# Will this change to a Trainium2 kernel pass its check?

The kernel runs 3 model parts in a row (gte, moonl, ernie) on the 8 cores of one Trainium2 chip. It is written with Tile and Bass and kept as a source tree under src/, which a build step joins into one file. The check builds it, runs it in the instruction-level simulator with the race detector on, and compares the outputs with a reference. The source before the change passes.

## The change

~~~diff
--- a/src/common/exchange.py
+++ b/src/common/exchange.py
@@ -14,12 +14,13 @@
         peer = get_hbm_peer(arm.pa)
         k.nc.gpsimd.remote_dma(dst, src, remote_sem=arrived, local_sem=sent, pid=peer.peer_pid, routing_id=peer.peer_routing_id,
                                dma_engine_mask=peer.peer_dma_mask)
-def to_die(k, dst, src, x, arrived, sent):
+def to_die(k, moves, sent):
     for arm in k.nc.gpsimd.switch_core_id(n=ARMS):
-        peer = PhysicalAddress.from_phys(logical_to_physical_core_id(arm.logical ^ x))
-        mask = get_dma_mask_from_physical(arm.pa.phys, peer.phys)
-        assert mask == 0xFFFF, (arm.logical, x, mask)
-        k.nc.gpsimd.remote_dma(dst, src, remote_sem=arrived, local_sem=sent, pid=peer.pnc, routing_id=peer.rid, dma_engine_mask=mask)
+        for x, dst, src, arrived in moves:
+            peer = PhysicalAddress.from_phys(logical_to_physical_core_id(arm.logical ^ x))
+            mask = get_dma_mask_from_physical(arm.pa.phys, peer.phys)
+            assert mask == 0xFFFF, (arm.logical, x, mask)
+            k.nc.gpsimd.remote_dma(dst, src, remote_sem=arrived, local_sem=sent, pid=peer.pnc, routing_id=peer.rid, dma_engine_mask=mask)
 def route_to_first(arm):
     first = PhysicalAddress.from_phys(logical_to_physical_core_id(arm.logical - arm.logical % 8))
     return first, get_dma_mask_from_physical(arm.pa.phys, first.phys)
--- a/src/ernie/keys.py
+++ b/src/ernie/keys.py
@@ -1,36 +1,26 @@
 from src.common.stream import landed
 GROUPS = [list(range(g, min(g + 4, 66))) for g in range(0, 66, 4)]
-FIRST, SECOND = range(0, 10), range(10, 17)
 def bank(k, g):
     return k.bank.f32(4 + g % 4, 128 * len(GROUPS[g]))
-def pe(k, groups):
+def pe(k):
     pe, e, s = k.nc.tensor, k.e, k.s
     landed(k, pe, "kc")
-    for g in groups:
+    pe.wait_ge(s.lx, 1)
+    pe.wait_ge(s.lz, 1)
+    pe.wait_ge(s.rw, 1)
+    for g, tiles in enumerate(GROUPS):
         if g >= 4:
             pe.wait_ge(s.kev_a if g % 2 else s.kev_d, g // 2 - 1)
-        for x, n in enumerate(GROUPS[g]):
+        for x, n in enumerate(tiles):
             last = pe.matmul(bank(k, g)[:, 128 * x : 128 * x + 128], e.kc[:, n // 11, n % 11, :], k.c.id[:], start=True, stop=True)
         last.then_inc(s.kp, 1)
-def pe_first(k):
-    s = k.s
-    k.nc.tensor.wait_ge(s.lx, 1)
-    k.nc.tensor.wait_ge(s.lz, 1)
-    k.nc.tensor.wait_ge(s.rw, 1)
-    pe(k, FIRST)
-def pe_second(k):
-    s = k.s
-    k.nc.tensor.wait_ge(s.nm, 5)
-    pe(k, SECOND)
-    k.nc.tensor.wait_ge(s.kev_a, 8)
-    k.nc.tensor.wait_ge(s.kev_d, 9)
-def take(k, engine, copy, sem, groups):
-    for g in groups:
+def take(k, engine, copy, sem, parity):
+    for g in range(parity, len(GROUPS), 2):
         engine.wait_ge(k.s.kp, g + 1)
         first = GROUPS[g][0]
         copy(k.e.kT[:, first : first + len(GROUPS[g])].rearrange("p t n -> p (t n)"), bank(k, g)).then_inc(sem, 1)
-def act(k, groups):
-    take(k, k.nc.scalar, k.nc.scalar.copy, k.s.kev_a, [g for g in groups if g % 2])
-def dve(k, groups):
-    take(k, k.nc.vector, k.nc.vector.tensor_copy, k.s.kev_d, [g for g in groups if g % 2 == 0])
+def act(k):
+    take(k, k.nc.scalar, k.nc.scalar.copy, k.s.kev_a, 1)
+def dve(k):
+    take(k, k.nc.vector, k.nc.vector.tensor_copy, k.s.kev_d, 0)
 
--- a/src/gte/mlp.py
+++ b/src/gte/mlp.py
@@ -41,6 +41,6 @@
     g, s = k.g, k.s
     for x, arrived in ((1, s.xp1_1), (2, s.xp1_2), (3, s.xp1_3)):
         k.nc.gpsimd.wait_ge(s.pt, x)
-        exchange.to_die(k, g.psum[:, x - 1], g.part[:, x - 1], x, arrived, s.s_part)
+        exchange.to_die(k, [(x, g.psum[:, x - 1], g.part[:, x - 1], arrived)], s.s_part)
     norms.ln_pool(k, 1, 0, g.c[:], g.xg[:], col(k, "gte_g_m"))
 
--- a/src/gte/oproj.py
+++ b/src/gte/oproj.py
@@ -51,6 +51,5 @@
     g, s = k.g, k.s
     norms.ln_pool(k, 0, 0, g.c[:], g.xg[:], col(k, "gte_g_a"))
     k.nc.gpsimd.wait_ge(s.no, 1)
-    for x in range(1, 4):
-        exchange.to_die(k, g.x1T[:, x], g.x1T[:, 0], x, s.xx1, s.s_x1)
+    exchange.to_die(k, [(x, g.x1T[:, x], g.x1T[:, 0], s.xx1) for x in range(1, 4)], s.s_x1)
 
--- a/src/moonl/mlp.py
+++ b/src/moonl/mlp.py
@@ -34,7 +34,7 @@
     s = k.s
     for x, arrived in ((1, s.xp2_1), (2, s.xp2_2), (3, s.xp2_3)):
         k.nc.gpsimd.wait_ge(s.pt, 3 + x)
-        exchange.to_die(k, k.m.mrecv[:, x - 1], k.m.mpart[:, x - 1], x, arrived, s.s_mpart)
+        exchange.to_die(k, [(x, k.m.mrecv[:, x - 1], k.m.mpart[:, x - 1], arrived)], s.s_mpart)
     k.nc.gpsimd.wait_ge(k.s.y3, 1)
     exchange.to_partner(k, k.e.x6[:, 1], k.e.x6[:, 0], k.s.xy, k.s.s_y)
 
--- a/src/moonl/oproj.py
+++ b/src/moonl/oproj.py
@@ -11,6 +11,8 @@
     pe, m, s = k.nc.tensor, k.m, k.s
     landed(k, pe, "mwo")
     pe.wait_ge(s.dg, 16)
+    pe.wait_ge(s.nm, 5)
+    warm.keep(k, 6, 5)
     pe.wait_ge(s.xm, GOT)
     for r in range(8):
         last = pe.transpose(k.bank.bf(6, 512)[:, 64 * r : 64 * r + 64], m.mixR[:, r, :], k.c.id[:64, :64])
@@ -40,6 +42,5 @@
     rms_dve(k, 2, 1, m.xg2[:], m.rs2[:], m.h2[:, 0])
 def pool(k):
     k.nc.gpsimd.wait_ge(k.s.no, 5)
-    for x in range(1, 4):
-        exchange.to_die(k, k.m.h2[:, x], k.m.h2[:, 0], x, k.s.xx2, k.s.s_h2)
+    exchange.to_die(k, [(x, k.m.h2[:, x], k.m.h2[:, 0], k.s.xx2) for x in range(1, 4)], k.s.s_h2)
 
--- a/src/schedule.py
+++ b/src/schedule.py
@@ -100,10 +100,9 @@
     m_inp.pe(k)
     m_proj.pe(k)
     g_rows.pe(k)
-    e_keys.pe_first(k)
+    e_keys.pe(k)
     m_lift.pe(k)
     m_attn.pe(k, k.ma)
-    e_keys.pe_second(k)
     m_oproj.pe(k)
     m_mlp.pe(k)
     m_rows.pe(k)
@@ -123,10 +122,9 @@
     g_mlp.act(k)
     m_inp.act(k)
     m_proj.act(k)
-    e_keys.act(k, e_keys.FIRST)
+    e_keys.act(k)
     m_lift.act(k)
     attention.act(k, k.ma)
-    e_keys.act(k, e_keys.SECOND)
     m_oproj.act(k)
     m_mlp.act(k)
     m_rows.act(k)
@@ -146,10 +144,9 @@
     m_inp.dve(k)
     m_proj.dve(k)
     g_rows.dve(k)
-    e_keys.dve(k, e_keys.FIRST)
+    e_keys.dve(k)
     m_lift.dve(k)
     attention.dve(k, k.ma)
-    e_keys.dve(k, e_keys.SECOND)
     m_oproj.dve(k)
     m_mlp.dve(k)
     m_rows.dve(k)
~~~

## Review

The diff moves the second part of the ernie key groups, 10 to 16, ahead of m_lift and m_attn, where groups 0 to 9 already stand; all use banks 4 to 7 through bank(k, g). In src/schedule.py, where the last hunks sit, what stands before and after e_keys on each engine?

~~~text
$ cat -n src/schedule.py | sed -n '85,164p'
85	    k.nc.tensor.wait_ge(k.s.ones, 1)
86	    warm.keep(k, 6, 7)
87	    g_turn.pe(k, (0, 1, 2))
88	    g_turn.pe_biases(k)
89	    g_qkv.pe(k, 0)
90	    g_turn.pe(k, (3, 4))
91	    g_turn.pe_tables(k)
92	    g_qkv.pe(k, 1)
93	    g_qkv.pe(k, 2)
94	    g_qkv.pe_values(k)
95	    g_attn.pe(k, k.ga)
96	    g_turn.pe_own(k)
97	    params.pe(k)
98	    g_oproj.pe(k)
99	    g_mlp.pe(k)
100	    m_inp.pe(k)
101	    m_proj.pe(k)
102	    g_rows.pe(k)
103	    e_keys.pe_first(k)
104	    m_lift.pe(k)
105	    m_attn.pe(k, k.ma)
106	    e_keys.pe_second(k)
107	    m_oproj.pe(k)
108	    m_mlp.pe(k)
109	    m_rows.pe(k)
110	    e_qkv.pe(k)
111	    e_attn.pe(k)
112	    e_oproj.pe(k)
113	    e_mlp.pe(k)
114	    e_mlp.finish_pe(k)
115	def act(k):
116	    consts.act_loads(k)
117	    k.nc.scalar.preload_act_table_set("natural_log_exp_and_others")
118	    g_turn.act(k)
119	    g_qkv.act(k)
120	    attention.act(k, k.ga)
121	    g_turn.act_own(k)
122	    g_oproj.act(k)
123	    g_mlp.act(k)
124	    m_inp.act(k)
125	    m_proj.act(k)
126	    e_keys.act(k, e_keys.FIRST)
127	    m_lift.act(k)
128	    attention.act(k, k.ma)
129	    e_keys.act(k, e_keys.SECOND)
130	    m_oproj.act(k)
131	    m_mlp.act(k)
132	    m_rows.act(k)
133	    e_qkv.act(k)
134	    e_attn.act(k)
135	    e_oproj.act(k)
136	    e_mlp.act(k)
137	    e_mlp.finish_act(k)
138	def dve(k):
139	    k.pid_dve = k.nc.vector.partition_id()
140	    g_turn.dve(k)
141	    g_qkv.dve(k)
142	    attention.dve(k, k.ga)
143	    params.dve(k)
144	    g_oproj.dve(k)
145	    g_mlp.dve(k)
146	    m_inp.dve(k)
147	    m_proj.dve(k)
148	    g_rows.dve(k)
149	    e_keys.dve(k, e_keys.FIRST)
150	    m_lift.dve(k)
151	    attention.dve(k, k.ma)
152	    e_keys.dve(k, e_keys.SECOND)
153	    m_oproj.dve(k)
154	    m_mlp.dve(k)
155	    m_rows.dve(k)
156	    e_qkv.dve(k)
157	    m_rows.dve_land(k)
158	    e_attn.dve(k)
159	    e_oproj.dve(k)
160	    e_mlp.dve(k)
161	    e_mlp.finish_dve(k)
162	def run(tc, ins, outs):
163	    nc = tc.nc
164	    k = SimpleNamespace(tc=tc, nc=nc, ins=ins, outs=outs, s=sems.make(tc), bank=arena.Banks(nc), tables=consts.tables(nc))
~~~

Lines 103 to 106 show m_lift and m_attn between the two key parts; bank and semaphore homes were not shown beyond arena.Banks and sems.make. The diff counts kp, kev_a, kev_d and fills kT from kc: where is each of these names, the warm.keep helper and the bank calls used?

~~~text
$ grep -rnE '\b(kp|kev_a|kev_d|kT|kc|nm)\b|warm\.keep|def keep|bank\.(f32|bf)\(4|class Banks|to_die' src
src/gte/turn.py:26:        warm.keep(k, WARM[n], 5)
src/gte/turn.py:31:        last = pe.transpose(k.bank.bf(4, 2, at=2 * part), k.c.b_rows[:, 128 * part : 128 * part + 128], k.c.id[:2, :2])
src/gte/turn.py:68:    nc.vector.tensor_copy(c.qkb[:], k.bank.bf(4, 4)).then_inc(s.par, 1)
src/gte/mlp.py:22:    warm.keep(k, 6, 1)
src/gte/mlp.py:38:    norms.ln_dve_sum(k, 1, tiles(k.bank.f32(4, 480)), tiles(g.u[:]), g.zb[:], g.z[:])
src/gte/mlp.py:44:        exchange.to_die(k, g.psum[:, x - 1], g.part[:, x - 1], x, arrived, s.s_part)
src/gte/attn.py:18:        return k.bank.f32(4 + (5 * h + i) % 2, 320)
src/gte/attn.py:45:    k.nc.gpsimd.wait_ge(k.s.nm, 3)
src/gte/oproj.py:13:    warm.keep(k, 6, 5)
src/gte/oproj.py:22:    warm.keep(k, 2, 5)
src/gte/oproj.py:30:    warm.keep(k, 7, 5)
src/gte/oproj.py:55:        exchange.to_die(k, g.x1T[:, x], g.x1T[:, 0], x, s.xx1, s.s_x1)
src/ernie/mlp.py:27:    act.activation(e.eact[:], k.bank.f32(4, 72), ACT.Silu).then_inc(s.eh, 1)
src/ernie/attn.py:11:    pe.wait_ge(s.kev_d, 9)
src/ernie/attn.py:12:    pe.wait_ge(s.kev_a, 8)
src/ernie/attn.py:20:                last = pe.matmul(bank(k, part)[:, t, 8 * j : 8 * j + 8], e.kT[:, 11 * j + first + t, :], e.eq6[:, 0:8, j], start=t == 0 and j == 0, stop=t == n - 1 and j == SEQ - 1)
src/ernie/plan.py:6:KEYS = stack(W0, W1, ("kc", (P, 6, 11, 128), BF), ("ewg", (P, 8, 384), BF))
src/ernie/plan.py:7:CACHE = stack(W3, W3 + 34 * KB, ("kT", (P, 66, 128), BF), ("vc", (P, 6, 11, 128), BF))
src/ernie/loads.py:9:    return cache(k, "kc", k.e.kc, "ernie_k_past")
src/ernie/oproj.py:23:        last = pe.transpose(k.bank.bf(4, 1024, rows=(0, 3))[:, t * 128 : t * 128 + 128], e.eh2[:, t, :], k.c.id[:])
src/ernie/oproj.py:50:    dve.tensor_copy(e.hrow[:], k.bank.bf(4, 1024, rows=(0, 3))).then_inc(s.er3, 1)
src/ernie/keys.py:5:    return k.bank.f32(4 + g % 4, 128 * len(GROUPS[g]))
src/ernie/keys.py:8:    landed(k, pe, "kc")
src/ernie/keys.py:11:            pe.wait_ge(s.kev_a if g % 2 else s.kev_d, g // 2 - 1)
src/ernie/keys.py:13:            last = pe.matmul(bank(k, g)[:, 128 * x : 128 * x + 128], e.kc[:, n // 11, n % 11, :], k.c.id[:], start=True, stop=True)
src/ernie/keys.py:14:        last.then_inc(s.kp, 1)
src/ernie/keys.py:23:    k.nc.tensor.wait_ge(s.nm, 5)
src/ernie/keys.py:25:    k.nc.tensor.wait_ge(s.kev_a, 8)
src/ernie/keys.py:26:    k.nc.tensor.wait_ge(s.kev_d, 9)
src/ernie/keys.py:29:        engine.wait_ge(k.s.kp, g + 1)
src/ernie/keys.py:31:        copy(k.e.kT[:, first : first + len(GROUPS[g])].rearrange("p t n -> p (t n)"), bank(k, g)).then_inc(sem, 1)
src/ernie/keys.py:33:    take(k, k.nc.scalar, k.nc.scalar.copy, k.s.kev_a, [g for g in groups if g % 2])
src/ernie/keys.py:35:    take(k, k.nc.vector, k.nc.vector.tensor_copy, k.s.kev_d, [g for g in groups if g % 2 == 0])
src/moonl/proj.py:53:    pk = k.bank.f32(4, 32, rows=(0, 64))
src/moonl/mlp.py:31:    dve.tensor_tensor(x6[:, 0], first(k.bank.f32(4, 512)), first(m.mu[:]), op=ALU.add).then_inc(s.y3, 1)
src/moonl/mlp.py:32:    dve.tensor_tensor(m.y1T[:].rearrange("p t n -> p (t n)"), k.bank.f32(4, 512), m.mu[:], op=ALU.add).then_inc(s.y1, 1)
src/moonl/mlp.py:37:        exchange.to_die(k, k.m.mrecv[:, x - 1], k.m.mpart[:, x - 1], x, arrived, s.s_mpart)
src/moonl/attn.py:10:        return k.bank.f32(4 + b % 2, 512 - 128 * b)
src/moonl/attn.py:47:    k.nc.gpsimd.wait_ge(k.s.nm, 5)
src/moonl/inp.py:21:    warm.keep(k, 5, 7)
(57 lines in all)
~~~

The grep showed src/ernie/attn.py lines 11 and 12 wait for kev counts, while the diff drops the tensor-engine waits after group 16; kT lies in the W3 stack of src/ernie/plan.py. One hazard is that bank(k, g), banks 4 to 7, is rewritten before the copies leave it. Line 10 of src/moonl/attn.py names banks 4 and 5: what orders those writes?

~~~text
$ cat -n src/moonl/attn.py | sed -n '1,60p'
1	from types import SimpleNamespace
2	from src.common import attention, exchange
3	from src.common.exchange import SENT
4	from src.moonl.config import BLOCKS, SCALE
5	def describe(k):
6	    nc, m = k.nc, k.m
7	    def bank_m(n):
8	        return k.bank.f32(n % 4, 128 * (n % 4 + 1))
9	    def bank_t(h, b):
10	        return k.bank.f32(4 + b % 2, 512 - 128 * b)
11	    def scores(n):
12	        h, b = divmod(n, 4)
13	        keys = 128 * (b + 1)
14	        nc.tensor.matmul(bank_m(n), m.mq[:, h, 128 * b : keys], m.mk[:, h, 0:keys], start=True, stop=False)
15	        return nc.tensor.matmul(bank_m(n)[:, 128 * b :], k.c.id[:], k.c.mask[:], start=False, stop=True)
16	    def scores_t(h, b):
17	        st = bank_t(h, b)
18	        nc.tensor.matmul(st, m.mk[:, h, 128 * b : 128 * b + 128], m.mq[:, h, 128 * b :], start=True, stop=False)
19	        nc.tensor.matmul(st[:, 0:128], k.c.mask[:], k.c.id[:], start=False, stop=False)
20	        diag = m.mdiag[:, 4 * h + b : 4 * h + 4].rearrange("p n q -> p (n q)")
21	        return nc.tensor.matmul(st, k.c.ones[:], diag, start=False, stop=True)
22	    def bank_v(h):
23	        return k.bank.f32(6 + h, 260).rearrange("p (b d) -> p b d", d=65)
24	    def weights(h, b):
25	        n = 512 - 128 * b
26	        return [(m.mpT[:, h, b, :n], slice(0, n))]
27	    def values(h, b):
28	        for qb in range(b, BLOCKS):
29	            last = nc.tensor.matmul(bank_v(h)[:, qb], m.mpT[:, h, b, 128 * (qb - b) : 128 * (qb - b) + 128], m.mv[:, b, h, :], start=b == 0 and qb == 0, stop=b == BLOCKS - 1)
30	        return last
31	    def normal(h):
32	        return m.mix[:, :, 64 * h : 64 * h + 64], bank_v(h)[:, :, 0:64], bank_v(h)[:, :, 64], m.mrc[:, h]
33	    return SimpleNamespace(tiles=((0, 1, 2, 3), (4, 5, 6, 7)), t=4, slots=4, m0=8, t0=15, h0=3, scores=scores, scores_t=scores_t, values=values, bank_m=bank_m, bank_t=bank_t,
34	                           weights=weights, scale=SCALE, mx=m.mmx, diag=m.mdiag, normal=normal)
35	def pe(k, a):
36	    pe, s = k.nc.tensor, k.s
37	    pe.wait_ge(s.ke, 2)
38	    pe.wait_ge(s.ko, 2)
39	    pe.wait_ge(s.qo_d, 1)
40	    pe.wait_ge(s.qo_a, 1)
41	    pe.wait_ge(s.vv, 4)
42	    pe.wait_ge(s.ones, 5)
43	    attention.pe(k, a)
44	def pool(k):
45	    m = k.m
46	    k.nc.gpsimd.wait_ge(k.s.s_lat, 4 * SENT)
47	    k.nc.gpsimd.wait_ge(k.s.nm, 5)
48	    exchange.to_all(k, m.mixR[:], m.mix[:], k.s.xm, k.s.s_mmix, "rearrange", "R (S i) b n -> S (b i) R n", i=16)
~~~

The listing of src/schedule.py has m_lift.pe at line 104, and the diff puts all key groups directly before it; its banks have not been shown. Hazard: the last copies of groups 13 to 16 may still be pending there. Which banks does the lift write, and which waits stand before them?

~~~text
$ cat -n src/moonl/lift.py | sed -n '1,60p'
1	from src.common.exchange import GOT
2	from src.common.stream import landed
3	def blocks(ap):
4	    return ap.rearrange("p (b r i) -> p b r i", b=4, r=8)
5	def from_cores(ap):
6	    return ap.rearrange("p r (b i) -> p b r i", b=4)
7	def pe(k):
8	    pe, m, s = k.nc.tensor, k.m, k.s
9	    landed(k, pe, "mlift")
10	    pe.wait_ge(s.lp, 2)
11	    for h in range(2):
12	        for t in range(2):
13	            last = pe.matmul(k.bank.f32(h, 512, rows=(0, 64)), m.lift[:, t, h, 0:64], m.latP[:, t, :], start=t == 0, stop=t == 1)
14	        last.then_inc(s.kn, 1)
15	    pe.wait_ge(s.qx, 1)
16	    for b in range(4):
17	        for t in range(2):
18	            last = pe.matmul(k.bank.f32(2, 512)[:, 128 * b : 128 * b + 128].rearrange("p (h e) -> p h e", h=2), m.latP[:, t, b * 128 : b * 128 + 128],
19	                             m.lift[:, t, :, 64:128], start=t == 0, stop=t == 1)
20	    last.then_inc(s.vp, 1)
21	def act(k):
22	    act, m, s = k.nc.scalar, k.m, k.s
23	    for h in range(2):
24	        act.wait_ge(s.kn, h + 1)
25	        act.copy(m.mk[0:64, h, :], k.bank.f32(h, 512, rows=(0, 64))).then_inc(s.ke, 1)
26	    act.wait_ge(s.xn, GOT)
27	    act.wait_ge(s.xr, GOT)
28	    act.copy(blocks(m.mq[0:96, 1]), from_cores(m.qA[:, :, 64:128])).then_inc(s.qo_a, 1)
29	def dve(k):
30	    dve, m, s = k.nc.vector, k.m, k.s
31	    dve.wait_ge(s.xl, GOT)
32	    for t in range(2):
33	        dve.tensor_copy(blocks(m.latP[:, t]), from_cores(m.latA[:, :, t])).then_inc(s.lp, 1)
34	    dve.wait_ge(s.xn, GOT)
35	    dve.wait_ge(s.xr, GOT)
36	    dve.tensor_copy(blocks(m.mq[0:96, 0]), from_cores(m.qA[:, :, 0:64])).then_inc(s.qo_d, 1)
37	    dve.wait_ge(s.vp, 4)
38	    dve.tensor_copy(m.mv[:, :, :, 0:64], k.bank.f32(2, 512).rearrange("p (b h e) -> p b h e", b=4, h=2)).then_inc(s.vv, 1)
39	def pool(k):
40	    pool, m, s = k.nc.gpsimd, k.m, k.s
41	    pool.memset(m.mv[:, :, :, 64:65], 1.0).then_inc(s.ones, 1)
42	    pool.wait_ge(s.ones, 3)
43	    for t in (m.mq, m.mk):
44	        pool.memset(t[96:128], 0.0).then_inc(s.ones, 1)
45	    pool.wait_ge(s.ones, 5)
46	    pool.wait_ge(s.xk, GOT)
47	    for h in range(2):
48	        pool.tensor_copy(blocks(m.mk[64:96, h]), from_cores(m.krA[64:96])).then_inc(s.ko, 1)
~~~

The lift lines show banks 0, 1 and 2, and src/moonl/attn.py line 37 waits for ke, which line 25 of the lift raises in scalar-engine order after the moved copies. A second hazard is memory: kT at W3 of src/ernie/plan.py is now written whole before attention. Which tiles of the other plans stack on W0, W1 and W3?

~~~text
$ grep -rnE 'stack\(|\bW[0-9] *[,=+]|KB\b' src
src/gte/plan.py:1:from src.common.arena import ACTS, ACTS_END, KB, LAND, W0, W1, W2, W3, stack
src/gte/plan.py:3:KEEP = stack(LAND, LAND + 16 * KB, ("land0", (80, 8, 768), BF), ("recv", (40, 8, 192), BF))
src/gte/plan.py:4:MLP = stack(W0, W1, ("wg", (P, 6, 768), BF), ("wu", (P, 6, 768), BF), ("wd", (P, 6, 768), BF))
src/gte/plan.py:5:WO = stack(W1, W2, ("woA", (P, 4, 768), BF), ("woB", (P, 2, 768), BF))
src/gte/plan.py:6:IN = stack(
src/gte/plan.py:7:    W2, W3,
src/gte/plan.py:11:ATT = stack(
src/gte/plan.py:16:OWN = stack(ACTS_END - 3 * KB, ACTS_END, ("xo", (80, 768), BF), ("xoT", (P, 6, 80), BF))
src/gte/plan.py:17:ACT = stack(
src/gte/plan.py:18:    ACTS + 1920, ACTS_END - 3 * KB,
src/ernie/plan.py:1:from src.common.arena import END, KB, W0, W1, W2, W3, stack
src/ernie/plan.py:5:KEEP = {**stack(LATER, LATER + 2 * KB, ("h2R", (24, 1024), BF)), **stack(LATER + 2 * KB, LATER + 5 * KB, ("parts", (P, 8, 192), BF)), **stack(LATER + 5 * KB, LATER + 6 * KB, ("x2A", (P, 8, 24), F32))}
src/ernie/plan.py:6:KEYS = stack(W0, W1, ("kc", (P, 6, 11, 128), BF), ("ewg", (P, 8, 384), BF))
src/ernie/plan.py:7:CACHE = stack(W3, W3 + 34 * KB, ("kT", (P, 66, 128), BF), ("vc", (P, 6, 11, 128), BF))
src/ernie/plan.py:8:PROJ = stack(W3 + 34 * KB, END, ("ewq", (P, 8, 1024), BF))
src/ernie/plan.py:9:SMALL = stack(W2 + 22 * KB + 512, W3, ("ewk", (P, 8, 128), BF), ("ewv", (P, 8, 128), BF), ("ewd", (P, 3, 1024), BF))
src/ernie/plan.py:10:OUT = stack(W0, W0 + 17 * KB, ("ewo", (P, 8, 1024), BF))
src/ernie/plan.py:11:MLP = stack(W2, W3, ("ewu", (P, 8, 384), BF))
src/ernie/plan.py:12:PARTNER = stack(moonl.BASE, moonl.ACT["x2"][0], ("x6", (P, 2, 8, 3), BF), ("xoR", (P, 8, 3), F32))
src/ernie/plan.py:13:ACTS = stack(
src/ernie/plan.py:20:ROWS = {**stack(moonl.ACT["mhid"][0], moonl.ACT["mpart"][0], ("erows", (24, 1024), BF)), **stack(moonl.ACT["mact"][0] + 2 * KB, moonl.ACT["mhid"][0], ("hrow", (3, 1024), BF))}
src/moonl/plan.py:1:from src.common.arena import ACTS, ACTS_END, END, KB, LAND, LAND_END, W1, W2, W3, stack
src/moonl/plan.py:3:KEEP = stack(LAND + 16 * KB, LAND_END, ("land1", (64, 8, 1024), BF), ("latA", (P, 8, 2, 64), BF), ("krA", (96, 8, 64), BF), ("qA", (96, 8, 128), BF))
src/moonl/plan.py:4:MLP = {**stack(W1, W2, ("mwd", (P, 6, 1024), BF)), **stack(W2, W3, ("mwg", (P, 8, 704), BF), ("mwu", (P, 8, 704), BF))}
src/moonl/plan.py:5:OUT = stack(W3 + 34 * KB, END, ("mwo", (P, 8, 1024), BF))
src/moonl/plan.py:6:IN = stack(W3, W3 + 34 * KB, ("wq9", (P, 9, 12, 128), BF), ("wkv", (P, 8, 288), BF), ("lift", (P, 2, 2, 128), BF), ("tab", (64, 2, 16), BF), ("tab8", (64, 2, 8, 16), BF))
src/moonl/plan.py:8:ATT = stack(
src/moonl/plan.py:15:ACT = stack(
src/moonl/plan.py:20:LATE = {**stack(ACT["xg2"][0], ACT["rs2"][0], ("mu", (P, 512), F32)), **stack(ACT["mact"][0], ACT["mhid"][0], ("mrows", (64, 1024), BF)),
src/moonl/plan.py:21:        **stack(ACT["mpart"][0], ACT["mrecv"][0], ("sq2", (P, 8, 64), BF)), **stack(ACT["mrecv"][0], ACT["y1T"][0], ("mixT", (P, 8, 64), BF))}
src/common/arena.py:3:KB = 1024
src/common/arena.py:4:CONST, CONST_END = 16 * KB, 21 * KB
src/common/arena.py:5:LAND, LAND_END = 21 * KB, 58 * KB
src/common/arena.py:6:ACTS, ACTS_END = 58 * KB, 97 * KB
src/common/arena.py:7:W0, W1, W2, W3, END = 97 * KB, 125 * KB, 137 * KB, 171 * KB, 223 * KB + 512
src/common/arena.py:11:def stack(start, end, *items):
src/common/consts.py:9:PLAN = stack(
~~~

The same lines leave open whether the counts ke 2, qo_d 1, qo_a 1, vv 4, lx, lz, rw, kp and kev are reached by other increments. Who raises and who awaits each of these semaphores, and dg, nm and xm of the diff in src/moonl/oproj.py?

~~~text
$ grep -rnE 's\.(ke|qo_d|qo_a|vv|lx|lz|rw|kp|kev_a|kev_d|nm|dg|xm|no|lp|xl)\b|def wait_stream|then_inc\(a?\.?sem' src
src/gte/turn.py:44:    pe.wait_ge(s.dg, 8)
src/gte/turn.py:52:    last.then_inc(sem, 1)
src/gte/mlp.py:13:    pe.wait_ge(s.no, 1)
src/gte/mlp.py:35:    dve.wait_ge(s.no, 2)
src/gte/attn.py:40:    k.nc.tensor.wait_ge(k.s.vv, 3)
src/gte/attn.py:45:    k.nc.gpsimd.wait_ge(k.s.nm, 3)
src/gte/rows.py:4:    pe.wait_ge(s.no, 3)
src/gte/rows.py:11:    dve.tensor_copy(g.rows[:], k.bank.bf(7, 768, rows=(0, 80))).then_inc(s.rw, 1)
src/gte/rows.py:12:    dve.wait_ge(s.rw, 1)
src/gte/rows.py:13:    dve.tensor_copy(g.land0[:, 0, :], g.rows[:]).then_inc(s.rw, 1)
src/gte/rows.py:15:    k.nc.gpsimd.wait_ge(k.s.rw, 1)
src/gte/qkv.py:54:        act.copy(g.v[:, tiles[0] : tiles[-1] + 1, :, 0:64], v_bank(k, i).rearrange("p t (h d) -> p t h d", h=3)).then_inc(s.vv, 1)
src/gte/oproj.py:53:    k.nc.gpsimd.wait_ge(s.no, 1)
src/ernie/mlp.py:39:    k.nc.gpsimd.wait_ge(k.s.qo_d, 1)
src/ernie/mlp.py:40:    k.nc.gpsimd.wait_ge(k.s.qo_a, 1)
src/ernie/attn.py:11:    pe.wait_ge(s.kev_d, 9)
src/ernie/attn.py:12:    pe.wait_ge(s.kev_a, 8)
src/ernie/qkv.py:21:    pe.wait_ge(s.no, 6)
src/ernie/qkv.py:37:    dve.tensor_tensor(e.eh6[:], e.exg[:], spread(e.ers[:].rearrange("p (s n) -> p s n", s=2), 2, 8), op=ALU.mult).then_inc(s.no, 1)
src/ernie/oproj.py:21:    pe.wait_ge(s.no, 7)
src/ernie/oproj.py:48:    dve.tensor_tensor(e.eh2[:], e.exg2[:], spread(e.ers2[:], 1, 8), op=ALU.mult).then_inc(s.no, 1)
src/ernie/keys.py:11:            pe.wait_ge(s.kev_a if g % 2 else s.kev_d, g // 2 - 1)
src/ernie/keys.py:14:        last.then_inc(s.kp, 1)
src/ernie/keys.py:17:    k.nc.tensor.wait_ge(s.lx, 1)
src/ernie/keys.py:18:    k.nc.tensor.wait_ge(s.lz, 1)
src/ernie/keys.py:19:    k.nc.tensor.wait_ge(s.rw, 1)
src/ernie/keys.py:23:    k.nc.tensor.wait_ge(s.nm, 5)
src/ernie/keys.py:25:    k.nc.tensor.wait_ge(s.kev_a, 8)
src/ernie/keys.py:26:    k.nc.tensor.wait_ge(s.kev_d, 9)
src/ernie/keys.py:29:        engine.wait_ge(k.s.kp, g + 1)
src/ernie/keys.py:31:        copy(k.e.kT[:, first : first + len(GROUPS[g])].rearrange("p t n -> p (t n)"), bank(k, g)).then_inc(sem, 1)
src/ernie/keys.py:33:    take(k, k.nc.scalar, k.nc.scalar.copy, k.s.kev_a, [g for g in groups if g % 2])
src/ernie/keys.py:35:    take(k, k.nc.vector, k.nc.vector.tensor_copy, k.s.kev_d, [g for g in groups if g % 2 == 0])
src/moonl/proj.py:10:    pe.wait_ge(s.no, 4)
src/moonl/proj.py:47:    act.copy(m.krT[64:96, :], k.bank.bf(5, 64, rows=(64, 96))).then_inc(s.lx, 1)
src/moonl/proj.py:59:    dve.tensor_tensor(m.latT[:], pl, cast(col(k, "moonl_g_c"), 64), op=ALU.mult).then_inc(s.lz, 1)
src/moonl/proj.py:69:    pool.wait_ge(s.lx, 1)
src/moonl/proj.py:71:    pool.wait_ge(s.lz, 1)
src/moonl/proj.py:72:    exchange.to_all(k, m.latA[:].rearrange("p r t n -> p r (t n)"), m.latT[:].rearrange("p t n -> p (t n)"), s.xl, s.s_lat, "repeat", "R p f -> S p R f")
src/moonl/mlp.py:10:    pe.wait_ge(s.no, 5)
(75 lines in all)
~~~

The grep of the plans put kT and the moonl weight wq9 both at W3; the next grep showed lx and lz each raised once, and rw raised twice in the lines it printed; its tail was cut off. Where does the moonl plan, in lines 8 to 21, place its tiles, so that the attention-time bytes can be compared with kT at W3?

~~~text
$ cat -n src/moonl/plan.py | sed -n '1,30p'
1	from src.common.arena import ACTS, ACTS_END, END, KB, LAND, LAND_END, W1, W2, W3, stack
2	from src.common.isa import BF, F32, P
3	KEEP = stack(LAND + 16 * KB, LAND_END, ("land1", (64, 8, 1024), BF), ("latA", (P, 8, 2, 64), BF), ("krA", (96, 8, 64), BF), ("qA", (96, 8, 128), BF))
4	MLP = {**stack(W1, W2, ("mwd", (P, 6, 1024), BF)), **stack(W2, W3, ("mwg", (P, 8, 704), BF), ("mwu", (P, 8, 704), BF))}
5	OUT = stack(W3 + 34 * KB, END, ("mwo", (P, 8, 1024), BF))
6	IN = stack(W3, W3 + 34 * KB, ("wq9", (P, 9, 12, 128), BF), ("wkv", (P, 8, 288), BF), ("lift", (P, 2, 2, 128), BF), ("tab", (64, 2, 16), BF), ("tab8", (64, 2, 8, 16), BF))
7	BASE = ACTS + 1920 + 960 + 1536
8	ATT = stack(
9	    BASE, ACTS_END,
10	    ("msq", (P, 6, 64), BF), ("mxg", (P, 8, 64), F32), ("mrs", (P, 64), F32), ("h", (P, 8, 64), BF), ("csT", (P, 2, 64), BF), ("qn", (P, 8, 64), BF), ("qr", (P, 2, 2, 64), BF),
11	    ("mt", (P, 4, 2, 64), F32), ("kt", (64, 4, 16), F32), ("ss", (64, 1), F32), ("junk", (64, 256), BF), ("lat", (64, 256), BF), ("kr", (64, 32), BF), ("latT", (P, 2, 64), BF),
12	    ("krT", (96, 64), BF), ("latP", (P, 2, 512), BF), ("mq", (P, 2, 512), BF), ("mk", (P, 2, 512), BF), ("mv", (P, 4, 2, 65), BF), ("mpT", (P, 2, 4, 512), BF),
13	    ("mdiag", (P, 8, 128), BF), ("mmx", (P, 8), F32), ("mrc", (P, 2, 4), F32), ("mix", (P, 4, 128), BF),
14	)
15	ACT = stack(
16	    BASE, ACTS_END,
17	    ("mixR", (64, 8, 128), BF), ("x2", (P, 8, 64), F32), ("xg2", (P, 8, 64), F32), ("rs2", (P, 64), F32), ("h2", (P, 4, 8, 64), BF),
18	    ("mact", (P, 2, 512), F32), ("mhid", (P, 6, 256), BF), ("mpart", (P, 3, 512), BF), ("mrecv", (P, 3, 512), BF), ("y1T", (P, 8, 64), BF),
19	)
20	LATE = {**stack(ACT["xg2"][0], ACT["rs2"][0], ("mu", (P, 512), F32)), **stack(ACT["mact"][0], ACT["mhid"][0], ("mrows", (64, 1024), BF)),
21	        **stack(ACT["mpart"][0], ACT["mrecv"][0], ("sq2", (P, 8, 64), BF)), **stack(ACT["mrecv"][0], ACT["y1T"][0], ("mixT", (P, 8, 64), BF))}
22	ACT_END = ACT["y1T"][0] + 1024
23	PLAN = {**KEEP, **MLP, **OUT, **IN, **ATT, **ACT, **LATE}
~~~

Following the a object returned by line 33 of src/moonl/attn.py, the engine side of attention is in src/common/attention.py. Bank 4 to 7 writes there now follow the last key copies, and nm must reach 5. Which waits precede the first writes of each bank, and who raises nm?

~~~text
$ cat -n src/common/attention.py | sed -n '1,78p'
1	from src.common.isa import ACT, ALU, AX, cast
2	def pe(k, a):
3	    pe, s = k.nc.tensor, k.s
4	    def score(n):
5	        if n >= a.slots:
6	            pe.wait_ge(s.rd, a.m0 + n - a.slots + 1)
7	        a.scores(n).then_inc(s.sm, 1)
8	    def mix(n):
9	        h, i = divmod(n, a.t)
10	        if i == 0 and h >= 2:
11	            pe.wait_ge(s.nm, a.h0 + h - 1)
12	        last = a.values(h, i)
13	        if i == a.t - 1:
14	            last.then_inc(s.pv, 1)
15	    for n in a.tiles[0]:
16	        score(n)
17	    last = len(a.tiles) * a.t - 1
18	    for n in range(last + 1):
19	        h, i = divmod(n, a.t)
20	        ahead = a.tiles[h + 1] if h + 1 < len(a.tiles) else ()
21	        if n >= 2:
22	            pe.wait_ge(s.p, a.t0 + n - 1)
23	        if i == 0:
24	            pe.wait_ge(s.dg, a.m0 + a.tiles[h][-1] + 1)
25	        a.scores_t(h, i).then_inc(s.st, 1)
26	        if n >= 2:
27	            mix(n - 2)
28	        if i < len(ahead):
29	            score(ahead[i])
30	    for n in (last - 1, last):
31	        pe.wait_ge(s.p, a.t0 + n + 1)
32	        mix(n)
33	def pool(k, a):
34	    pool, s = k.nc.gpsimd, k.s
35	    for n in range(a.tiles[-1][-1] + 1):
36	        rows = a.bank_m(n).shape[0]
37	        if rows < 128:
38	            pool.wait_ge(s.dg, a.m0 + n)
39	        pool.wait_ge(s.rd, a.m0 + n + 1)
40	        pool.tensor_scalar(a.diag[:rows, n, :rows], k.c.id[:rows, :rows], a.mx[:rows, n : n + 1], -1.0, op0=ALU.mult, op1=ALU.mult).then_inc(s.dg, 1)
41	def act(k, a):
42	    act, s = k.nc.scalar, k.s
43	    for h in range(len(a.tiles)):
44	        if h >= 2:
45	            act.wait_ge(s.pv, a.h0 + h - 1)
46	        for i in range(a.t):
47	            act.wait_ge(s.st, a.t0 + a.t * h + i + 1)
48	            for out, cols in a.weights(h, i):
49	                last = act.activation(out, a.bank_t(h, i)[:, cols], ACT.Exp, scale=a.scale)
50	            last.then_inc(s.p, 1)
51	def dve(k, a):
52	    dve, s = k.nc.vector, k.s
53	    def maxima(n):
54	        ps = a.bank_m(n)
55	        rows = ps.shape[0]
56	        dve.wait_ge(s.sm, a.m0 + n + 1)
57	        dve.tensor_reduce(a.mx[:rows, n : n + 1], ps, axis=AX.X, op=ALU.max).then_inc(s.rd, 1)
58	    def normal(h):
59	        out, mixed, sums, recip = a.normal(h)
60	        dve.wait_ge(s.pv, a.h0 + h + 1)
61	        dve.reciprocal(recip, sums).then_inc(s.ls, 1)
62	        dve.wait_ge(s.ls, a.h0 + h + 1)
63	        dve.tensor_tensor(out, mixed, cast(recip, mixed.shape[-1]), op=ALU.mult).then_inc(s.nm, 1)
64	    for h, tiles in enumerate(a.tiles):
65	        for n in tiles:
66	            maxima(n)
67	        if h >= 2:
68	            normal(h - 2)
69	    for h in range(max(0, len(a.tiles) - 2), len(a.tiles)):
70	        normal(h)
~~~

The diff puts warm.keep(k, 6, 5) behind a wait for nm 5 in src/moonl/oproj.py, while line 23 of src/moonl/attn.py names bank 6 for values. What follows in this stage on banks 4 to 7, and what do its other engines wait for?

~~~text
$ cat -n src/moonl/oproj.py | sed -n '1,45p'
1	from src.common import exchange, warm
2	from src.common.consts import col
3	from src.common.exchange import GOT
4	from src.common.isa import ALU, cast
5	from src.common.norms import rms_act, rms_dve, rms_pe
6	from src.common.stream import landed
7	from src.moonl.inp import x
8	def out(k):
9	    return k.bank.f32(0, 512).rearrange("p (t n) -> p t n", t=8)
10	def pe(k):
11	    pe, m, s = k.nc.tensor, k.m, k.s
12	    landed(k, pe, "mwo")
13	    pe.wait_ge(s.dg, 16)
14	    pe.wait_ge(s.xm, GOT)
15	    for r in range(8):
16	        last = pe.transpose(k.bank.bf(6, 512)[:, 64 * r : 64 * r + 64], m.mixR[:, r, :], k.c.id[:64, :64])
17	    last.then_inc(s.mtd, 1)
18	    warm.keep(k, 2, 5)
19	    pe.wait_ge(s.mtd, 4)
20	    for j in range(8):
21	        for r in range(8):
22	            last = pe.matmul(out(k)[:, j, :], m.mwo[:, r, j * 128 : j * 128 + 128], m.mixT[:, r, :], start=r == 0, stop=r == 7)
23	    last.then_inc(s.op, 1)
24	    warm.keep(k, 4, 5)
25	    rms_pe(k, 2, 1, m.sq2[:], k.bank.f32(1, 64), range(8))
26	    warm.keep(k, 7, 5)
27	def act(k):
28	    m = k.m
29	    k.nc.scalar.wait_ge(k.s.mtd, 3)
30	    k.nc.scalar.copy(m.mixT[:].rearrange("p r n -> p (r n)"), k.bank.bf(6, 512)).then_inc(k.s.mtd, 1)
31	    k.nc.scalar.wait_ge(k.s.rx, 2)
32	    rms_act(k, 2, 1, m.x2[:], m.sq2[:], m.rs2[:], k.bank.f32(1, 64), 8, k.c.eps[:, 1:2])
33	def dve(k):
34	    dve, m, s = k.nc.vector, k.m, k.s
35	    dve.wait_ge(s.op, 2)
36	    for first, last in ((0, 5), (6, 7)):
37	        dve.tensor_tensor(m.x2[:, first : last + 1], out(k)[:, first : last + 1], x(k, first, last), op=ALU.add).then_inc(s.rx, 1)
38	    dve.wait_ge(s.rx, 2)
39	    dve.tensor_tensor(m.xg2[:], m.x2[:], cast(col(k, "moonl_g_m"), 64), op=ALU.mult).then_inc(s.ng, 1)
40	    rms_dve(k, 2, 1, m.xg2[:], m.rs2[:], m.h2[:, 0])
41	def pool(k):
42	    k.nc.gpsimd.wait_ge(k.s.no, 5)
43	    for x in range(1, 4):
44	        exchange.to_die(k, k.m.h2[:, x], k.m.h2[:, 0], x, k.s.xx2, k.s.s_h2)
~~~

The moonl plan puts the attention tiles at BASE to ACTS_END, away from W3, and wq9 (9*12*128*2 = 27648 bytes) encloses kT (66*128*2 = 16896 bytes); nm rises at line 63 of src/common/attention.py. Two earlier greps were cut off: which remaining lines name kp, kev, ke, qo, nm, vv or wq9?

~~~text
$ grep -rnE '\bs\.(ke|vp|qo_d|qo_a|nm|vv|kp|kn|mtd|xm)\b|\b(kev_a|kev_d|kp|wq9)\b.*[\",]|def (landed|keep)|^ *(engine|nc|pe)\.wait_ge\((sem|getattr)' src
src/gte/attn.py:40:    k.nc.tensor.wait_ge(k.s.vv, 3)
src/gte/attn.py:45:    k.nc.gpsimd.wait_ge(k.s.nm, 3)
src/gte/qkv.py:42:        last.then_inc(s.vp, 1)
src/gte/qkv.py:53:        act.wait_ge(s.vp, i + 1)
src/gte/qkv.py:54:        act.copy(g.v[:, tiles[0] : tiles[-1] + 1, :, 0:64], v_bank(k, i).rearrange("p t (h d) -> p t h d", h=3)).then_inc(s.vv, 1)
src/gte/oproj.py:21:    last.then_inc(s.mtd, 1)
src/gte/oproj.py:23:    pe.wait_ge(s.mtd, 2)
src/gte/oproj.py:35:    k.nc.scalar.wait_ge(k.s.mtd, 1)
src/gte/oproj.py:42:    last.then_inc(k.s.mtd, 1)
src/ernie/mlp.py:39:    k.nc.gpsimd.wait_ge(k.s.qo_d, 1)
src/ernie/mlp.py:40:    k.nc.gpsimd.wait_ge(k.s.qo_a, 1)
src/ernie/attn.py:11:    pe.wait_ge(s.kev_d, 9)
src/ernie/attn.py:12:    pe.wait_ge(s.kev_a, 8)
src/ernie/keys.py:11:            pe.wait_ge(s.kev_a if g % 2 else s.kev_d, g // 2 - 1)
src/ernie/keys.py:14:        last.then_inc(s.kp, 1)
src/ernie/keys.py:23:    k.nc.tensor.wait_ge(s.nm, 5)
src/ernie/keys.py:25:    k.nc.tensor.wait_ge(s.kev_a, 8)
src/ernie/keys.py:26:    k.nc.tensor.wait_ge(s.kev_d, 9)
src/ernie/keys.py:29:        engine.wait_ge(k.s.kp, g + 1)
src/ernie/keys.py:33:    take(k, k.nc.scalar, k.nc.scalar.copy, k.s.kev_a, [g for g in groups if g % 2])
src/ernie/keys.py:35:    take(k, k.nc.vector, k.nc.vector.tensor_copy, k.s.kev_d, [g for g in groups if g % 2 == 0])
src/moonl/proj.py:21:            last = pe.matmul(out, m.wq9[:, t, j, :], m.h[:, t, :], start=t == 0, stop=t == 7)
src/moonl/attn.py:37:    pe.wait_ge(s.ke, 2)
src/moonl/attn.py:39:    pe.wait_ge(s.qo_d, 1)
src/moonl/attn.py:40:    pe.wait_ge(s.qo_a, 1)
src/moonl/attn.py:41:    pe.wait_ge(s.vv, 4)
src/moonl/attn.py:47:    k.nc.gpsimd.wait_ge(k.s.nm, 5)
src/moonl/attn.py:48:    exchange.to_all(k, m.mixR[:], m.mix[:], k.s.xm, k.s.s_mmix, "rearrange", "R (S i) b n -> S (b i) R n", i=16)
src/moonl/reorder.py:7:        src = m.wq9[:, t + 1].rearrange("p j n -> p (j n)").rearrange("p (h r e) -> p h r e", h=2, r=8)
src/moonl/reorder.py:8:        pool.tensor_copy(m.wq9[:, t, 0:8].rearrange("p r (h e) -> p h r e", h=2), src[:, :, :, 0:64]).then_inc(s.ro, 1)
src/moonl/reorder.py:10:            out = m.wq9[:, t, 8 + 2 * h : 10 + 2 * h].rearrange("p x (r d) -> p x r d", r=8)
src/moonl/plan.py:6:IN = stack(W3, W3 + 34 * KB, ("wq9", (P, 9, 12, 128), BF), ("wkv", (P, 8, 288), BF), ("lift", (P, 2, 2, 128), BF), ("tab", (64, 2, 16), BF), ("tab8", (64, 2, 8, 16), BF))
src/moonl/lift.py:14:        last.then_inc(s.kn, 1)
src/moonl/lift.py:20:    last.then_inc(s.vp, 1)
src/moonl/lift.py:24:        act.wait_ge(s.kn, h + 1)
src/moonl/lift.py:25:        act.copy(m.mk[0:64, h, :], k.bank.f32(h, 512, rows=(0, 64))).then_inc(s.ke, 1)
src/moonl/lift.py:28:    act.copy(blocks(m.mq[0:96, 1]), from_cores(m.qA[:, :, 64:128])).then_inc(s.qo_a, 1)
src/moonl/lift.py:36:    dve.tensor_copy(blocks(m.mq[0:96, 0]), from_cores(m.qA[:, :, 0:64])).then_inc(s.qo_d, 1)
src/moonl/lift.py:37:    dve.wait_ge(s.vp, 4)
src/moonl/lift.py:38:    dve.tensor_copy(m.mv[:, :, :, 0:64], k.bank.f32(2, 512).rearrange("p (b h e) -> p b h e", b=4, h=2)).then_inc(s.vv, 1)
(54 lines in all)
~~~

src/moonl/oproj.py shows three separate to_die calls, which the diff merges under one switch. Whether one arm may hold several remote transfers, and whether the counts sent and received stay, was not shown. How does src/common/exchange.py define GOT, SENT and the arms, and do other functions issue several in one arm?

~~~text
$ cat -n src/common/exchange.py | sed -n '1,60p'
1	from concourse.replica_groups import PhysicalAddress, get_dma_mask_from_physical, get_hbm_peer, logical_to_physical_core_id
2	ARMS = 128
3	SENT = 16
4	FIRST_BITS = {1: 16, 2: 16, 3: 16, 4: 8, 5: 8, 6: 8, 7: 8}
5	FIRST_GOT = sum(FIRST_BITS.values())
6	GOT = 16
7	def to_all(k, dst, src, arrived, sent, kind, pattern, **sizes):
8	    k.nc.gpsimd.remote_dma_broadcast_einops(dst, src, remote_sem=arrived, local_sem=sent, sizes=sizes or None, **{kind: pattern})
9	def hello(k):
10	    k.nc.gpsimd.wait_ge(k.s.ones, 2)
11	    to_all(k, k.c.hello[:], k.c.zero[0:16, 0:16], k.s.hi, k.s.sent, "repeat", "R p f -> S p R f")
12	def to_partner(k, dst, src, arrived, sent):
13	    for arm in k.nc.gpsimd.switch_core_id(n=ARMS):
14	        peer = get_hbm_peer(arm.pa)
15	        k.nc.gpsimd.remote_dma(dst, src, remote_sem=arrived, local_sem=sent, pid=peer.peer_pid, routing_id=peer.peer_routing_id,
16	                               dma_engine_mask=peer.peer_dma_mask)
17	def to_die(k, dst, src, x, arrived, sent):
18	    for arm in k.nc.gpsimd.switch_core_id(n=ARMS):
19	        peer = PhysicalAddress.from_phys(logical_to_physical_core_id(arm.logical ^ x))
20	        mask = get_dma_mask_from_physical(arm.pa.phys, peer.phys)
21	        assert mask == 0xFFFF, (arm.logical, x, mask)
22	        k.nc.gpsimd.remote_dma(dst, src, remote_sem=arrived, local_sem=sent, pid=peer.pnc, routing_id=peer.rid, dma_engine_mask=mask)
23	def route_to_first(arm):
24	    first = PhysicalAddress.from_phys(logical_to_physical_core_id(arm.logical - arm.logical % 8))
25	    return first, get_dma_mask_from_physical(arm.pa.phys, first.phys)
26	def to_first(k, slots, src, arrived):
27	    for arm in k.nc.gpsimd.switch_core_id(n=ARMS):
28	        r = arm.logical % 8
29	        if r:
30	            first, mask = route_to_first(arm)
31	            assert mask.bit_count() == FIRST_BITS[r], (arm.logical, mask)
32	            k.nc.gpsimd.remote_dma(slots[r], src, remote_sem=arrived, local_sem=k.s.sent, pid=first.pnc, routing_id=first.rid, dma_engine_mask=mask)
33	            k.nc.gpsimd.sem_inc(arrived, FIRST_GOT)
34	        if r == 0 or FIRST_BITS[r] < SENT:
35	            k.nc.gpsimd.sem_inc(k.s.sent, SENT - FIRST_BITS.get(r, 0))
~~~

The exchange lines show to_first issuing at most one transfer per arm, so several per arm is not precedent there; GOT and SENT are constants of 16. proj.py line 21 is the tensor reader of wq9, before the keys; ke, qo_d and qo_a have single raisers. How do the loads of kc, ewo and vc stand in src/ernie/loads.py?

~~~text
$ grep -rnE . src/ernie/loads.py
1:from concourse import bass
2:from src.common.stream import by_row, load, pieces
3:def cache(k, name, dst, source):
4:    half = k.pid % 2
5:    src = k.ins[source][:, :, :, :].rearrange("(i c x) h (p t) d -> c x h i p t d", c=4, x=2, p=128)[bass.ds(k.pid // 2, 1)].squeeze(0)
6:    return [load(name, dst[:, 3 * j + i], src[bass.ds(core, 1), bass.ds(half, 1), i].squeeze(0).squeeze(0))
7:            for j, core in enumerate((half, 1 - half)) for i in range(3)]
8:def keys(k):
9:    return cache(k, "kc", k.e.kc, "ernie_k_past")
10:def values(k):
11:    return cache(k, "vc", k.e.vc, "ernie_v_past")
12:def small(k):
13:    e = k.e
14:    return pieces("ewk", e.ewk[:], by_row(k, "ernie_w_k"), 8) + pieces("ewv", e.ewv[:], by_row(k, "ernie_w_v"), 8) + pieces("ewd", e.ewd[:], by_row(k, "ernie_w_down"), 3)
15:def queries(k):
16:    return pieces("ewq", k.e.ewq[:], by_row(k, "ernie_w_q"), 2)
17:def out_w(k):
18:    return pieces("ewo", k.e.ewo[:], by_row(k, "ernie_w_o"), 2)
19:def gate_w(k):
20:    return pieces("ewg", k.e.ewg[:], by_row(k, "ernie_w_gate"), 4)
21:def up_w(k):
22:    return pieces("ewu", k.e.ewu[:], by_row(k, "ernie_w_up"), 4)
~~~

src/ernie/loads.py showed kc arriving as six loads, but the gates of kc, mwo, ewo and vc were not shown. Library limits on a switch arm were not shown either. Does the check bear out that the waits read so far suffice, with both points still open?

## Verdict

1. The change runs all 17 key groups before m_lift and m_attn, drops the tensor-engine waits for kev_a 8 and kev_d 9, and puts the three to_die transfers of each oproj stage under one switch; each mlp transfer keeps its own.
2. Banks 4 to 7: lift.py lines 13 to 19 use banks 0 to 2. Attention writes banks 4 to 7 after attn.py lines 37 to 41. ke 2 and qo_a 1 follow the scalar copies, and qo_d 1 follows the vector copies, in engine order. This weighs most and is closed.
3. kT now fills early: 66*128*2 = 16896 bytes at W3, inside wq9's 9*12*128*2 = 27648. The tensor engine reads wq9 at proj.py line 21, before the keys; copies wait for kp. The attention tiles lie at BASE to ACTS_END.
4. Counts: ernie/attn.py lines 11 and 12 still await 9 even and 8 odd groups. Line 11 of keys.py is unchanged and each kev has one engine.
5. Order: the keys await lx, lz and rw, raised in m_proj and g_rows, which precede the keys on the scalar and vector engines, so no cycle is seen.
6. warm.keep on bank 5 likely follows the attention reads, since the tensor engine awaits p before the last mixes; nm 5 precedes it.
7. to_die keeps destinations, semaphores and order; several transfers per arm is open, likely harmless. Load gates were not read and are open, but key reads only move earlier.

Forecast: passes.

## The check

~~~text
tile_stack_gte_moonl_ernie.py: 43 modules, 1729 lines
Relative error of output 0 in the simulator: 3.685e-03
Relative error of output 1 in the simulator: 6.470e-03
Relative error of output 2 in the simulator: 8.131e-03
1 passed
~~~

## What the pass rests on

The check passed with all three outputs compared, which bears out the verdict but not its reason, and left load gates and switch limits unread. Scalar-engine order of the key copies ahead of ke and qo_a carried step 2. Does the race detector object once groups 13 and 15 are copied after m_lift.act?

The tensor engine waits in pe of keys.py for kev_a 6 at most, so the copies of groups 13 and 15 are ordered before attention by scalar-engine order ahead of ke and qo_a. Moving these two copies behind m_lift.act takes that away. Score block b = 1 then writes bank 5 after qo_a 1, with no wait on the copy of group 13, which still reads bank 5. The first wait for p stands only before a later block. A data race on bank 5 should follow.

~~~diff
--- a/src/ernie/keys.py
+++ b/src/ernie/keys.py
@@ -14,13 +14,15 @@
         for x, n in enumerate(tiles):
             last = pe.matmul(bank(k, g)[:, 128 * x : 128 * x + 128], e.kc[:, n // 11, n % 11, :], k.c.id[:], start=True, stop=True)
         last.then_inc(s.kp, 1)
-def take(k, engine, copy, sem, parity):
-    for g in range(parity, len(GROUPS), 2):
+def take(k, engine, copy, sem, start, end=len(GROUPS)):
+    for g in range(start, end, 2):
         engine.wait_ge(k.s.kp, g + 1)
         first = GROUPS[g][0]
         copy(k.e.kT[:, first : first + len(GROUPS[g])].rearrange("p t n -> p (t n)"), bank(k, g)).then_inc(sem, 1)
 def act(k):
-    take(k, k.nc.scalar, k.nc.scalar.copy, k.s.kev_a, 1)
+    take(k, k.nc.scalar, k.nc.scalar.copy, k.s.kev_a, 1, 13)
+def act_late(k):
+    take(k, k.nc.scalar, k.nc.scalar.copy, k.s.kev_a, 13)
 def dve(k):
     take(k, k.nc.vector, k.nc.vector.tensor_copy, k.s.kev_d, 0)
 
--- a/src/schedule.py
+++ b/src/schedule.py
@@ -124,6 +124,7 @@
     m_proj.act(k)
     e_keys.act(k)
     m_lift.act(k)
+    e_keys.act_late(k)
     attention.act(k, k.ma)
     m_oproj.act(k)
     m_mlp.act(k)
~~~

The race detector should report PsumBankConflict on PSUM bank 5 between the scalar copy of key group 13 and the tensor-engine write of score block b = 1 from src/moonl/attn.py line 18.

~~~text
tile_stack_gte_moonl_ernie.py: 43 modules, 1732 lines
E   concourse.bass_interp.WorkerRaceCondition: Worker process crashed during simulation: 1 (exit code 1), 2 (exit code 1), 3 (exit code 1), 4 (exit code 1), 6 (exit code 1), 7 (exit code 1), 8 (exit code 1)
E   Worker 1 raised bass_rust.PsumBankConflict: PSUM bank conflict (core 0): PE WRITE(banks) and the earlier Activation READ(banks) both use PSUM bank 5, partitions 0-31, and nothing orders them: the earlier instruction is Activation instruction #90 and engine PE is only synchronized with Activation instructions through #89. Two engines may not access one 2048-byte PSUM bank within the same 32-partition quadrant at the same time, reads included and whether or not their bytes overlap (here partitions 0-127 on Activation and 0-127 on PE): the bank is one single-ported RAM per partition and the hardware does not arbitrate. On trn2 the NEFF runs to completion and NRT reports TRAINIUM_NC_ERROR_TYPE_PSUM_COLLISION (NRT_EXEC_COMPLETED_WITH_ERR, code 1004), a colliding read can return corrupted data and a colliding Activation or DVE write is mostly dropped; measured for every pairing of a PE write, an Activation read or write and a DVE read or write in one block, clean across quadrants and across banks. Order the two with a semaphore wait, or put them on different banks. (neuron-cc's schedul
E   Prior Instruction I-7509 : ACT TensorCopy wait:S[kp]>=14 out=[dt.bfloat16@timed_kernel/kT_215_set+6656:[[8448, 128], [1, 512]]] in=[dt.float32@banks_set+2560:[[4096, 128], [1, 512]]]  update:S[kev_a]++1 layer=timed_kernel
E   Current Instruction I-6404 :  PE Matmult out=[dt.float32@banks_set+2560:[[4096, 128], [1, 384]]] in=[dt.bfloat16@timed_kernel/mq_188_set+128:[[1024, 128], [1, 384]], dt.bfloat16@timed_kernel/mk_189_set+128:[[1024, 128], [1, 128]]] start_tensor_calc=True stop_tensor_calc=False tile_size=(128, 128) tile_position=(0, 0)  layer=timed_kernel
E   Prior READ AP: PhysicalAccessPattern(ap=[[4096, 128], [1, 512]], offset=2560, dtype=dt.float32, dynamic_ap_info=None, memref='banks', memsetref='banks_set', shape_register=None, bass_ap=None)
E   Current WRITE AP: PhysicalAccessPattern(ap=[[4096, 128], [1, 384]], offset=2560, dtype=dt.float32, dynamic_ap_info=None, memref='banks', memsetref='banks_set', shape_register=None, bass_ap=None)
E   Prior Instruction Traceback:
E     File "test_sim_stack_gte_moonl_ernie.py", line 1161, in test_tile_stack_gte_moonl_ernie
E       _rtest()
E     File "test_sim_stack_gte_moonl_ernie.py", line 867, in test_tile_stack_gte_moonl_ernie
E       _ret = tile_stack_gte_moonl_ernie_kernel(tc, ins, outs)
E     File "src/main.py:6, in tile_stack_gte_moonl_ernie_kernel
E       schedule__run(tc, ins, outs)
E     File "src/schedule.py:171, in schedule__run
E       program(k)
E     File "src/schedule.py:127, in schedule__act
E       ernie_keys__act_late(k)
E     File "src/ernie/keys.py:25, in ernie_keys__act_late
E       ernie_keys__take(k, k.nc.scalar, k.nc.scalar.copy, k.s.kev_a, 13)
E     File "src/ernie/keys.py:21, in ernie_keys__take
E       copy(k.e.kT[:, first : first + len(ernie_keys__GROUPS[g])].rearrange("p t n -> p (t n)"), ernie_keys__bank(k, g)).then_inc(sem, 1)
E   Current Instruction Traceback:
E     File "test_sim_stack_gte_moonl_ernie.py", line 1161, in test_tile_stack_gte_moonl_ernie
E       _rtest()
E     File "test_sim_stack_gte_moonl_ernie.py", line 867, in test_tile_stack_gte_moonl_ernie
E       _ret = tile_stack_gte_moonl_ernie_kernel(tc, ins, outs)
E     File "src/main.py:6, in tile_stack_gte_moonl_ernie_kernel
E       schedule__run(tc, ins, outs)
E     File "src/schedule.py:171, in schedule__run
E       program(k)
E     File "src/schedule.py:105, in schedule__pe
E       moonl_attn__pe(k, k.ma)
E     File "src/moonl/attn.py:43, in moonl_attn__pe
E       common_attention__pe(k, a)
E     File "src/common/attention.py:25, in common_attention__pe
E       a.scores_t(h, i).then_inc(s.st, 1)
E     File "src/moonl/attn.py:18, in scores_t
E       nc.tensor.matmul(st, m.mk[:, h, 128 * b : 128 * b + 128], m.mq[:, h, 128 * b :], start=True, stop=False)
E   (The other workers' errors are in this exception's `raised`, and on stderr.)
1 failed
~~~

## Why

The changed kernel passed. On the scalar engine, e_keys.act copies the odd key groups out of their banks before m_lift.act raises ke and qo_a, and src/moonl/attn.py lines 37 and 40 await ke 2 and qo_a 1 before attention writes bank 5. With the copies of groups 13 and 15 moved behind m_lift.act, the run raised PsumBankConflict: the matmul of attn.py line 18 wrote bank 5 while nothing ordered the scalar copy awaiting kp 14 before it. That run does not separate ke from qo_a, nor test the vector copies, kT's bytes or the merged to_die transfers.

In these runs, bank 5 held where each scalar key copy stood before the tensor engine's next use of it, through engine order ahead of an awaited increment or a direct kev_a wait, and failed where group 13's copy had neither.

Read before the verdict: src/schedule.py:85-164, src/moonl/attn.py:1-60, src/moonl/lift.py:1-60, src/moonl/plan.py:1-30, src/common/attention.py:1-78, src/moonl/oproj.py:1-45, src/common/exchange.py:1-60.
